# Will this change to a Trainium2 kernel pass its check?

The kernel runs 3 model parts in a row (ditl, mixerb, mamba370) on the 8 cores of one Trainium2 chip. It is written with Tile and Bass and kept as a source tree under src/, which a build step joins into one file. The check builds it, runs it in the instruction-level simulator with the race detector on, and compares the outputs with a reference. The source before the change passes.

## The change

~~~diff
--- a/src/common/consts.py
+++ b/src/common/consts.py
@@ -1,7 +1,7 @@
 import numpy as np
 from concourse import mybir
 ALU = mybir.AluOpType
-NEVER = -1e30
+NEVER = -(2.0**100)
 EPSILONS = (1e-6, 1e-5)
 def dram(nc):
     return nc.inline_tensor(np.eye(256, dtype=np.float32), name="const_eye")
--- a/src/common/memory_map.py
+++ b/src/common/memory_map.py
@@ -98,6 +98,7 @@
 _put("y0_rows_a", [128, 2, 1024], BF16, "fin", "end")
 _put("ht", [128, 2, 768], BF16, "tok0", "tok1", at=BUFFERS["w_mod_a"][0])
 _put("u", [128, 3, 768], BF16, "tok0", "tok1")
+_put("tu_root", [128, 2, 384], BF16, "tok0", "tok1")
 _put("x1m", [128, 2, 768], BF16, "tok0", "sum1")
 _put("xc", [128, 2, 768], BF16, "chan0", "chan1")
 _put("hidm", [128, 3, 256], BF16, "chan0", "chan1")
--- a/src/common/mlp.py
+++ b/src/common/mlp.py
@@ -1,23 +1,23 @@
 from concourse import mybir
 ACTF = mybir.ActivationFunctionType
 N = 256
-def up_gelu(prog, sec, w, tiles, hid, bias, banks, ready=None, free=()):
+def up_gelu(prog, sec, w, tiles, hid, bias, banks, ready=None):
     nc, pe, act = prog.nc, prog.pe, prog.act
     outs = [prog.banks.f32(banks[m])[:, 0:N] for m in range(hid.shape[1])]
-    last, done = len(tiles) - 1, {}
+    order = [k for k, _ in ready] if ready else list(range(len(tiles)))
+    done = {}
     def step(m, k):
-        inst = nc.tensor.matmul(outs[m], w[:, k, m * 128 : (m + 1) * 128], tiles[k], start=k == 0, stop=k == last)
-        if k == last:
+        inst = nc.tensor.matmul(outs[m], w[:, k, m * 128 : (m + 1) * 128], tiles[k], start=k == order[0], stop=k == order[-1])
+        if k == order[-1]:
             done[m] = pe.up(inst)
     if ready:
-        for k in range(last + 1):
-            pe.after(ready[k])
+        for k, mark in ready:
+            pe.after(mark)
             for m in range(len(outs)):
-                pe.after(free[m] if k == 0 and m < len(free) else None)
                 step(m, k)
     else:
         for m in range(len(outs)):
-            for k in range(last + 1):
+            for k in range(len(tiles)):
                 step(m, k)
     made = []
     for m, out in enumerate(outs):
--- a/src/mixerb/channel_mix.py
+++ b/src/mixerb/channel_mix.py
@@ -5,7 +5,8 @@
     sb = prog.sb
     hc, hid = sb("hc"), sb("hidm")
     bias = sb("col_b")[:, B_UP[block] : B_UP[block] + 3]
-    made = up_gelu(prog, sec, sb(f"cu{block}"), [hc[:, ft, :] for ft in range(FT)], hid, bias, UP_BANKS, ready, (None, None, copied[0]))
+    prog.pe.after(copied[0])
+    made = up_gelu(prog, sec, sb(f"cu{block}"), [hc[:, ft, :] for ft in range(FT)], hid, bias, UP_BANKS, ready)
     down_parts(prog, sec, sb(f"cd{block}"), hid, sb(f"partm{block}"), made, DOWN, free=(copied[0], copied[1], None, made[0]))
     idle.table(prog, "exp")
     sec.hold(prog.pe, hc)
--- a/src/mixerb/channel_norm.py
+++ b/src/mixerb/channel_norm.py
@@ -1,49 +1,52 @@
 from concourse import mybir
 from src.common import idle
-from src.common.norms import inverse_root, root_and_shift, stats_from
-from src.mixerb.config import B_C, B_TD, EPS, FT, G_C, HALF, MEAN, RSTD, SHIFT, TURN_BANKS, VAR, WARM_BANK, X1_PAIRS
+from src.common.norms import inverse_root, stats_from
+from src.mixerb.config import B_C, B_TD, EPS, G_C, HALF, MEAN, RSTD, TURN_BANKS, VAR, WARM_BANK, X1_PAIRS
 ALU, ACTF = mybir.AluOpType, mybir.ActivationFunctionType
+ORDER = (4, 5, 0, 1, 2, 3)
 def normalize(prog, sec, block, mixed):
     nc, sb, banks = prog.nc, prog.sb, prog.banks
     pe, act, dve = prog.pe, prog.act, prog.dve
     x1, xc, hc, st, col = sb("x1m"), sb("xc"), sb("hc"), sb("stat3"), sb("col_b")
     wide = [banks.wide(p, HALF) for p in X1_PAIRS]
     halves = lambda t, j: t[:, j, :].rearrange("p (n f) -> p n f", n=2)
-    stats = []
+    rooted = []
     for j in range(2):
+        s = st[:, j, :]
         dve.after(mixed[j])
-        stats.append(stats_from(prog, [wide[j][:, 0, :], wide[j][:, 1, :]], st[:, j, :]))
-        if j == 0:
-            s = st[:, 0, :]
-            root = inverse_root(prog, s[:, RSTD : RSTD + 1], s[:, VAR : VAR + 1], EPS, stats[0])
-    shift = root_and_shift(prog, st[:, 1, :], EPS)
-    dve.after(root)
-    normed = [dve.up(nc.vector.tensor_scalar(halves(xc, 0), wide[0], s[:, MEAN : MEAN + 1], s[:, RSTD : RSTD + 1], ALU.subtract, ALU.mult))]
-    td_bias = [col[:, B_TD[block] + j : B_TD[block] + j + 1] for j in range(2)]
-    copied = [dve.up(nc.vector.tensor_scalar(halves(x1, 0), wide[0], td_bias[0], None, ALU.add))]
-    s = st[:, 1, :]
-    act.after(shift)
-    normed.append(act.up(nc.scalar.activation(halves(xc, 1), wide[1], ACTF.Identity, bias=s[:, SHIFT : SHIFT + 1], scale=s[:, RSTD : RSTD + 1])))
+        m = stats_from(prog, [wide[j][:, 0, :], wide[j][:, 1, :]], s)
+        rooted.append(inverse_root(prog, s[:, RSTD : RSTD + 1], s[:, VAR : VAR + 1], EPS, m))
     idle.table(prog, "gelu")
     idle.keep_warm(prog, sec, WARM_BANK, 14)
+    td_bias = [col[:, B_TD[block] + j : B_TD[block] + j + 1] for j in range(2)]
+    place = lambda ft: (TURN_BANKS[ft // 4], ft % 4 * 256)
     for j in range(2):
-        pe.after(normed[j])
-        for ft in range(FT):
-            c = ft % 3 * 256 + j * 128
-            inst = nc.tensor.transpose(banks.b16(TURN_BANKS[ft // 3])[:, c : c + 128], xc[:, j, ft * 128 : (ft + 1) * 128], sb("ident")[:])
-            if ft == 2:
-                half = pe.up(inst)
-        whole = pe.up(inst)
-    made = []
-    for ft in range(FT):
-        src = banks.b16(TURN_BANKS[ft // 3])[:, ft % 3 * 256 : (ft % 3 + 1) * 256]
-        gain, bias = col[:, G_C[block] + ft : G_C[block] + ft + 1], col[:, B_C[block] + ft : B_C[block] + ft + 1]
-        dve.after(half if ft == 0 else whole if ft == 3 else None)
-        made.append(dve.up(nc.vector.tensor_scalar(hc[:, ft, :], src, gain, bias, ALU.mult, ALU.add)))
-    dve.after(normed[1])
+        s = st[:, j, :]
+        dve.after(rooted[j])
+        m = dve.up(nc.vector.tensor_scalar(halves(xc, j), wide[j], s[:, MEAN : MEAN + 1], s[:, RSTD : RSTD + 1], ALU.subtract, ALU.mult))
+        pe.after(m)
+        if j == 0:
+            act.after(m)
+            copied = [act.up(nc.scalar.activation(halves(x1, 0), wide[0], ACTF.Identity, bias=td_bias[0]))]
+        for ft in ORDER:
+            bank, c = place(ft)
+            inst = nc.tensor.transpose(banks.b16(bank)[:, c + j * 128 : c + (j + 1) * 128], xc[:, j, ft * 128 : (ft + 1) * 128], sb("ident")[:])
+            if ft == ORDER[1]:
+                on_act = pe.up(inst)
+        turned = pe.up(inst)
+    act.after(on_act)
+    dve.after(turned)
+    made = {}
+    for ft in ORDER:
+        bank, c = place(ft)
+        src, scale, shift = banks.b16(bank)[:, c : c + 256], col[:, G_C[block] + ft : G_C[block] + ft + 1], col[:, B_C[block] + ft : B_C[block] + ft + 1]
+        if ft >= 4:
+            made[ft] = act.up(nc.scalar.activation(hc[:, ft, :], src, ACTF.Identity, bias=shift, scale=scale))
+        else:
+            made[ft] = dve.up(nc.vector.tensor_scalar(hc[:, ft, :], src, scale, shift, ALU.mult, ALU.add))
     copied.append(dve.up(nc.vector.tensor_scalar(halves(x1, 1), wide[1], td_bias[1], None, ALU.add)))
     sec.hold(pe, xc, sb("ident"))
     sec.hold(dve, xc, hc, col, x1, st, *banks.pairs)
-    sec.hold(act, xc, st, sb("eps"), *banks.pairs)
-    return made, copied
+    sec.hold(act, hc, col, st, sb("eps"), x1, banks.pair(TURN_BANKS[0] // 2), banks.pair(X1_PAIRS[0]))
+    return [(ft, made[ft]) for ft in (0, 4, 1, 2, 5, 3)], copied
 
--- a/src/mixerb/plan.py
+++ b/src/mixerb/plan.py
@@ -1,9 +1,9 @@
 from src.mixerb import channel_mix, channel_norm, sums, token_mix, token_norm
 def mix(prog, block, every):
     with prog.section(f"block{block}") as sec:
-        ready, read = token_norm.normalize(prog, sec, block, every)
+        ready, scaled = token_norm.normalize(prog, sec, block, every)
         token_mix.mix_bias(prog, sec, block)
-        mixed = token_mix.mix(prog, sec, block, every, ready, read)
+        mixed = token_mix.mix(prog, sec, block, every, ready, scaled)
         normed, copied = channel_norm.normalize(prog, sec, block, mixed)
         channel_mix.run(prog, sec, block, normed, copied)
     prog.exchange.scatter(f"partm{block}", prog.sb(f"partm{block}"))
--- a/src/mixerb/token_mix.py
+++ b/src/mixerb/token_mix.py
@@ -11,21 +11,20 @@
             for n in range(2):
                 nc.tensor.matmul(prog.banks.wide(m, HALF)[:, n, :], tu[:, j, m * 128 : (m + 1) * 128], bias[:, n * HALF : (n + 1) * HALF],
                                  start=j == 0, stop=False)
-def mix(prog, sec, block, every, ready, read):
+def mix(prog, sec, block, every, ready, scaled):
     nc, sb, banks = prog.nc, prog.sb, prog.banks
     pe, act = prog.pe, prog.act
-    h, u, tu, td = sb("ht"), sb("u"), sb(f"tu{block}"), sb(f"td{block}")
+    h, u, tu, td = sb("ht"), sb("u"), sb("tu_root"), sb(f"td{block}")
     sec.hold(pe, h, tu, td, u, every, sb("ident"))
     made = []
     up = lambda j, m, n: nc.tensor.matmul(banks.wide(m, HALF)[:, n, :], tu[:, j, m * 128 : (m + 1) * 128], h[:, j, n * HALF : (n + 1) * HALF],
                                           start=False, stop=j == 1)
-    pe.after(ready[0])
+    pe.after(ready[0], scaled)
     for m in range(3):
         for n in range(2):
             up(0, m, n)
-    pe.after(*read)
+    pe.after(ready[1])
     residual(prog, every, 0)
-    pe.after(ready[1])
     for m in range(3):
         up(1, m, 0)
         act.after(pe.up(up(1, m, 1)))
--- a/src/mixerb/token_norm.py
+++ b/src/mixerb/token_norm.py
@@ -3,30 +3,27 @@
 from src.common.norms import inverse_root, stats_from
 from src.common.store import turn_tile
 from src.mixerb.config import EPS, FT, HALF, MEAN, ROW_BANKS, RSTD, VAR, WARM_ROWS
-ALU = mybir.AluOpType
+ALU, ACTF = mybir.AluOpType, mybir.ActivationFunctionType
 D = FT * 128
 def normalize(prog, sec, block, every):
-    nc, sb, pe, dve = prog.nc, prog.sb, prog.pe, prog.dve
+    nc, sb, pe, act, dve = prog.nc, prog.sb, prog.pe, prog.act, prog.dve
     st, h, gain = sb("stat3"), sb("ht"), sb(f"g_t{block}")
     x = [prog.banks.b16(b)[:, 0:D] for b in ROW_BANKS]
     idle.keep_warm(prog, sec, WARM_ROWS, 10)
     turned = [pe.up(turn_tile(prog, prog.banks.b16(ROW_BANKS[j]), [every], j)) for j in range(2)]
-    rooted = []
+    ready = []
     for j in range(2):
         s = st[:, j, :]
         dve.after(turned[j])
         m = stats_from(prog, [x[j][:, 0:HALF], x[j][:, HALF:D]], s)
-        rooted.append(inverse_root(prog, s[:, RSTD : RSTD + 1], s[:, VAR : VAR + 1], EPS, m))
+        dve.after(m)
+        ready.append(dve.up(nc.vector.scalar_tensor_tensor(h[:, j, :], x[j], s[:, MEAN : MEAN + 1], gain[:], ALU.subtract, ALU.mult)))
+        act.after(inverse_root(prog, s[:, RSTD : RSTD + 1], s[:, VAR : VAR + 1], EPS, m))
+        scaled = act.up(nc.scalar.activation(sb("tu_root")[:, j, :], sb(f"tu{block}")[:, j, :], ACTF.Copy, scale=s[:, RSTD : RSTD + 1]))
     idle.table(prog, "gelu")
-    read, ready = [], []
-    for j in range(2):
-        s = st[:, j, :]
-        dve.after(rooted[j])
-        read.append(dve.up(nc.vector.tensor_scalar(h[:, j, :], x[j], s[:, MEAN : MEAN + 1], s[:, RSTD : RSTD + 1], ALU.subtract, ALU.mult)))
-        dve.after(read[j])
-        ready.append(dve.up(nc.vector.tensor_tensor(h[:, j, :], h[:, j, :], gain[:], ALU.mult)))
+    sec.hold(act, sb(f"tu{block}"), sb("tu_root"))
     sec.hold(pe, every, sb("ident"))
-    sec.hold(prog.act, st, sb("eps"))
+    sec.hold(act, st, sb("eps"))
     sec.hold(dve, st, h, gain)
-    return ready, read
+    return ready, scaled
 
~~~

## Review

The change adds a tile tu_root, moves work to the Activation engine and reorders waits. Which files make up the source tree, so that memory placement and waits can be followed?

~~~text
$ wc -l src/*
    1 src/NAME
  206 src/build.py
   27 src/common/arena.py
   14 src/common/banks.py
   48 src/common/consts.py
    4 src/common/elementwise.py
   34 src/common/exchange.py
    7 src/common/idle.py
   40 src/common/lanes.py
   13 src/common/loading.py
  145 src/common/memory_map.py
   57 src/common/mlp.py
   20 src/common/norms.py
   49 src/common/own_norm.py
   26 src/common/program.py
    9 src/common/softmax.py
   29 src/common/store.py
   28 src/common/stream.py
   59 src/ditl/attention.py
    8 src/ditl/config.py
   23 src/ditl/ffn.py
   28 src/ditl/finish.py
   20 src/ditl/fold.py
   35 src/ditl/loads.py
   46 src/ditl/mix.py
   51 src/ditl/mod.py
   38 src/ditl/norm1.py
    7 src/ditl/norm2.py
   27 src/ditl/own.py
   31 src/ditl/plan.py
   37 src/ditl/proj.py
   60 src/ditl/qkv.py
    8 src/main.py
   18 src/mamba370/config.py
   18 src/mamba370/conv.py
   62 src/mamba370/decay.py
   30 src/mamba370/loads.py
   52 src/mamba370/mixing.py
   22 src/mamba370/norm.py
   48 src/mamba370/out.py
   58 src/mamba370/plan.py
   35 src/mamba370/proj.py
   30 src/mamba370/setup.py
   12 src/mixerb/channel_mix.py
   48 src/mixerb/channel_norm.py
   13 src/mixerb/config.py
   20 src/mixerb/loads.py
   12 src/mixerb/plan.py
   28 src/mixerb/sums.py
   55 src/mixerb/token_mix.py
   31 src/mixerb/token_norm.py
   64 src/schedule.py
 1891 total
~~~

The listing showed the tree, with src/common/memory_map.py of 145 lines. How does _put in memory_map.py choose an offset?

~~~text
$ cat -n src/common/memory_map.py | sed -n '1,75p'
1	from concourse import mybir
2	ORDER = (
3	    "boot", "mod", "norm1", "qkv", "attn", "proj", "ffn", "fin",
4	    "tok0", "chan0", "sum0", "tok1", "chan1", "sum1",
5	    "min", "mixing", "mout", "msum", "end",
6	)
7	PHASE = {name: i for i, name in enumerate(ORDER)}
8	F32, BF16 = mybir.dt.float32, mybir.dt.bfloat16
9	SLAB = 212_000
10	BUFFERS = {}
11	_at = {"next": 0}
12	def _put(name, shape, dtype, born, dies, at=None):
13	    size = 4 if dtype == F32 else 2
14	    for d in shape[1:]:
15	        size *= d
16	    off = _at["next"] if at is None else at
17	    BUFFERS[name] = (off, shape, dtype, PHASE[born], PHASE[dies])
18	    _at["next"] = off + size + -size % 32
19	    return _at["next"]
20	_put("ident", [128, 128], BF16, "boot", "end", at=0)
21	_put("zeros", [128, 512], BF16, "boot", "end")
22	_put("steps", [128, 384], BF16, "boot", "end")
23	_put("mask3", [128, 384], BF16, "boot", "end")
24	_put("ones", [128, 128], BF16, "boot", "end")
25	_put("pick32", [128, 2, 32], F32, "boot", "boot")
26	_put("pick", [128, 2, 32], BF16, "boot", "end")
27	_put("b_v", [1, 128], BF16, "boot", "qkv")
28	_put("one", [1, 1], F32, "boot", "end")
29	_put("one_row", [1, 128], F32, "boot", "end")
30	_put("rms_row", [1, 1, 32], F32, "sum1", "sum1")
31	_put("ones_row", [1, 512], BF16, "boot", "end")
32	_put("vec_a", [22, 128], BF16, "boot", "attn")
33	_put("vec_m", [48, 128], BF16, "boot", "mod")
34	_put("vec_b", [78, 128], BF16, "boot", "attn")
35	_put("col_a", [128, 22], F32, "boot", "end")
36	_put("col_m", [128, 48], F32, "boot", "qkv")
37	_put("col_b", [128, 78], F32, "boot", "end")
38	_put("eps", [128, 2], F32, "boot", "end")
39	_put("heads", [128, 12], BF16, "boot", "end")
40	_put("skip", [128, 4], F32, "boot", "end")
41	_put("cond_in", [1, 128], BF16, "boot", "mod")
42	_put("cond", [128, 1], BF16, "mod", "mod")
43	_put("mod_mine_a", [128, 16], F32, "mod", "mod")
44	_put("mod_mine_b", [128, 32], F32, "mod", "mod")
45	_put("mod", [128, 48], F32, "norm1", "end")
46	_put("stat1", [128, 4, 20], F32, "norm1", "norm1")
47	_put("gated", [128, 2, 8], F32, "norm1", "end")
48	_put("shift2", [128, 8], BF16, "proj", "proj")
49	_put("b_up", [128, 4], F32, "proj", "ffn")
50	_put("cen", [128, 8, 32], F32, "proj", "end")
51	_put("sq", [128, 8, 32], BF16, "proj", "end")
52	_put("root", [128, 32], F32, "proj", "end")
53	_put("stat2", [128, 64], F32, "attn", "attn")
54	_put("w_mod_a", [128, 2048], BF16, "boot", "mod", at=11_776)
55	_put("w_mod_b", [128, 4096], BF16, "boot", "mod")
56	_put("w_q", [128, 8, 128], BF16, "boot", "qkv")
57	_put("w_k", [128, 8, 128], BF16, "boot", "qkv")
58	_put("w_v", [128, 8, 128], BF16, "boot", "qkv")
59	_put("w_o", [128, 8, 1024], BF16, "boot", "proj")
60	_put("w_up", [128, 8, 512], BF16, "boot", "ffn")
61	_put("w_dn", [128, 4, 1024], BF16, "boot", "sum0")
62	for _i in range(2):
63	    _put(f"g_t{_i}", [128, 768], BF16, "boot", "sum1")
64	    _put(f"b_t{_i}", [128, 768], BF16, "boot", "sum1")
65	    _put(f"tu{_i}", [128, 2, 384], BF16, "boot", "sum1")
66	    _put(f"td{_i}", [128, 3, 256], BF16, "boot", "sum1")
67	    _put(f"cu{_i}", [128, 6, 384], BF16, "boot", "sum1")
68	    _put(f"cd{_i}", [128, 3, 768], BF16, "boot", "sum1")
69	_put("w_in", [128, 8, 772], BF16, "boot", "min")
70	_put("w_om", [128, 2, 1024], BF16, "boot", "mout")
71	for _i in range(4):
72	    _x = _put(f"x{_i}", [128, 1024], BF16, "boot", "norm1", at=110_208 if _i == 0 else None)
73	_put("xh", [128, 4, 1024], BF16, "norm1", "norm1")
74	_put("hT", [128, 8, 512], BF16, "norm1", "qkv")
75	_put("qT", [128, 512], BF16, "qkv", "attn")
~~~

What do the remaining lines of memory_map.py place beside tu_root, and what lifetimes do they give?

~~~text
$ cat -n src/common/memory_map.py | sed -n '76,145p'
76	_put("kT", [128, 512], BF16, "qkv", "attn")
77	_put("val", [128, 4, 128], BF16, "qkv", "attn")
78	for _i in range(4):
79	    _put(f"prob{_i}", [128, 512], BF16, "attn", "attn")
80	for _i in range(4):
81	    _put(f"probT{_i}", [128, 4, 128], BF16, "attn", "attn")
82	for _i in range(2):
83	    _put(f"mix{_i}", [128, 128], BF16, "attn", "attn")
84	_put("xo", [64, 1024], BF16, "boot", "norm1")
85	_put("xoT", [128, 8, 64], F32, "norm1", "proj")
86	for _h in "ba":
87	    _put("mixT_" + _h, [128, 8, 32], BF16, "attn", "proj")
88	    _put("x1_" + _h, [128, 8, 32], F32, "proj", "sum1")
89	    _put("x1h_" + _h, [128, 8, 32], BF16, "proj", "proj")
90	    _put("h2_" + _h, [128, 8, 32], BF16, "proj", "ffn")
91	    _put("y0_" + _h, [128, 8, 32], BF16, "fin", "min")
92	_put("diag", [128, 18, 128], BF16, "boot", "mixing")
93	_put("ub", [128, 4, 260], BF16, "boot", "min")
94	for _h in "ba":
95	    _put("hid_" + _h, [128, 4, 256], BF16, "ffn", "sum0", at=_x - 8192 if _h == "b" else None)
96	    _put("part_" + _h, [128, 8, 8, 32], BF16, "ffn", "tok1")
97	_put("y0_rows_b", [128, 2, 1024], BF16, "fin", "tok1", at=BUFFERS["hT"][0])
98	_put("y0_rows_a", [128, 2, 1024], BF16, "fin", "end")
99	_put("ht", [128, 2, 768], BF16, "tok0", "tok1", at=BUFFERS["w_mod_a"][0])
100	_put("u", [128, 3, 768], BF16, "tok0", "tok1")
101	_put("x1m", [128, 2, 768], BF16, "tok0", "sum1")
102	_put("xc", [128, 2, 768], BF16, "chan0", "chan1")
103	_put("hidm", [128, 3, 256], BF16, "chan0", "chan1")
104	_put("hc", [128, 6, 256], BF16, "chan0", "chan1", at=BUFFERS["prob0"][0])
105	for _i in range(2):
106	    _put(f"partm{_i}", [128, 8, 6, 32], BF16, f"chan{_i}", f"sum{_i}")
107	_put("x2_own", [128, 6, 32], BF16, "sum0", "sum0")
108	_put("y1", [128, 6, 32], BF16, "sum1", "end")
109	_put("y1_rows", [128, 2, 768], BF16, "min", "end", at=BUFFERS["prob0"][0])
110	_put("stat3", [128, 2, 20], F32, "tok0", "chan1", at=BUFFERS["stat1"][0])
111	_put("uc", [128, 4, 256], BF16, "min", "mixing", at=BUFFERS["w_o"][0])
112	_put("rst", [128, 256], F32, "min", "min")
113	_put("tok", [128, 2], F32, "min", "min")
114	_put("gu", [128, 2, 256], F32, "min", "min")
115	_put("sg", [128, 2, 256], BF16, "min", "mixing")
116	for _n in ("dt_pre", "dt_low", "dt", "a", "neg_run"):
117	    _put(_n, [128, 2, 4], F32, "min", "mixing")
118	_put("a_parts", [128, 2, 2, 4], BF16, "min", "mixing")
119	_put("rate", [128, 4], F32, "min", "mixing")
120	_put("fade", [128, 4, 384], BF16, "min", "mixing")
121	_put("link", [128, 384], BF16, "min", "mixing")
122	_put("lf", [128, 4, 384], BF16, "mixing", "mixing")
123	_put("vdt", [128, 2, 256], BF16, "mixing", "mixing")
124	for _n in ("m2", "m2g", "sqm"):
125	    _put(_n, [128, 2, 256], BF16, "mixing", "mout")
126	_put("partu", [128, 8, 9, 32], BF16, "mout", "msum")
127	_put("rst2", [128, 32], F32, "msum", "msum")
128	_put("tmp2", [128, 8, 32], F32, "msum", "msum")
129	_put("y2", [128, 8, 32], BF16, "msum", "end")
130	for _n in ("00", "01", "10", "11"):
131	    _put("y2_rows" + _n, [128, 512], BF16, "end", "end", at=BUFFERS["w_o"][0] if _n == "00" else None)
132	_put("mod_all_a", [128, 8, 16], F32, "boot", "end", at=164_864)
133	_put("mod_all_b", [128, 8, 32], F32, "boot", "end")
134	for _h in "ba":
135	    _put("mix_all_" + _h, [128, 8, 32], BF16, "boot", "end")
136	    _put("h2_all_" + _h, [128, 8, 8, 32], BF16, "boot", "end")
137	    _put("part_all_" + _h, [128, 8, 8, 32], BF16, "boot", "end")
138	_put("y0_all_a", [128, 8, 8, 32], BF16, "boot", "end")
139	_put("y0_all_b", [128, 8, 6, 32], BF16, "boot", "end")
140	_put("y0_rest_b", [128, 8, 2, 32], BF16, "boot", "end")
141	_put("rms_all", [1, 1, 8, 32], F32, "boot", "end")
142	_put("partm_all", [128, 8, 6, 32], BF16, "boot", "end")
143	_put("x2_all", [128, 8, 6, 32], BF16, "boot", "end")
144	_put("y1_all", [128, 8, 6, 32], BF16, "boot", "end")
145	_put("partu_all", [128, 8, 9, 32], BF16, "boot", "end")
~~~

The chain from ht at 11776 gives ht to 14848, u to 19456, tu_root to 20992, x1m to 24064, xc to 27136 and hidm to 28672, which stays below w_o at 30208 (w_mod_a 4096, w_mod_b 8192 and three weights of 2048 bytes after 11776). How do the engine lanes count up and wait with after in lanes.py?

~~~text
$ cat -n src/common/lanes.py | sed -n '1,40p'
1	from concourse import mybir
2	ENGINES = ("pe", "act", "dve", "pool")
3	class Lane:
4	    def __init__(self, tc, name, engine):
5	        self.name, self.eng, self.n = name, engine, 0
6	        self.sem = tc.alloc_semaphore("lane_" + name)
7	    def up(self, inst):
8	        inst.then_inc(self.sem, 1)
9	        self.n += 1
10	        return (self, self.n)
11	    def after(self, *marks):
12	        for m in marks:
13	            if m is not None:
14	                self.eng.wait_ge(m[0].sem, m[1])
15	class Section:
16	    def __init__(self, prog, name):
17	        self.prog, self.name, self.done, self.held = prog, name, {}, []
18	    def __enter__(self):
19	        for lane in self.prog.lanes:
20	            lane.n = 0
21	        self.guard = self.prog.tc.tile_critical(name=self.name, done=self.done)
22	        self.guard.__enter__()
23	        return self
24	    def free(self, mark, *tensors):
25	        self.done.setdefault((mark[0].sem, mark[1]), []).extend(t[:] for t in tensors)
26	    def hold(self, lane, *tensors):
27	        self.held.append((lane, tensors))
28	    def loaded(self, sem, count, *tensors):
29	        self.done.setdefault((sem, count), []).extend(t[:] for t in tensors)
30	    def __exit__(self, kind, value, trace):
31	        if kind is None:
32	            for lane, tensors in [h for h in self.held if h[0].n]:
33	                self.free((lane, lane.n), *tensors)
34	            for lane in self.prog.lanes:
35	                if lane.n:
36	                    self.done.setdefault((lane.sem, lane.n), [])
37	        return self.guard.__exit__(kind, value, trace)
38	def make_lanes(tc):
39	    nc = tc.nc
40	    return [Lane(tc, n, e) for n, e in zip(ENGINES, (nc.tensor, nc.scalar, nc.vector, nc.gpsimd))]
~~~

How are PSUM banks and pairs defined in banks.py, and what does banks.pair(i) return?

~~~text
$ cat -n src/common/banks.py | sed -n '1,14p'
1	from concourse import mybir
2	F32, BF16 = mybir.dt.float32, mybir.dt.bfloat16
3	WORDS = 512
4	class Banks:
5	    def __init__(self, nc):
6	        self.pairs = [nc.alloc_psum_tensor(f"pair{i}", [128, 2 * WORDS], F32) for i in range(4)]
7	    def pair(self, i):
8	        return self.pairs[i]
9	    def f32(self, bank):
10	        return self.pairs[bank // 2][:, bank % 2 * WORDS : (bank % 2 + 1) * WORDS]
11	    def b16(self, bank):
12	        return self.f32(bank).bitcast(BF16)
13	    def wide(self, i, cols):
14	        return self.pairs[i][:].rearrange("p (b c) -> p b c", b=2)[:, :, :cols]
~~~

Which bank numbers does src/mixerb/config.py give to TURN_BANKS, X1_PAIRS, UP_BANKS, ROW_BANKS and WARM_BANK?

~~~text
$ cat -n src/mixerb/config.py | sed -n '1,13p'
1	EPS = 1e-6
2	FT = 6
3	OWN = 32
4	HALF = 384
5	BLOCKS = (0, 1)
6	G_C, B_C, B_UP, B_DN, B_TU = (0, 12), (6, 18), (24, 27), (30, 36), (42, 45)
7	B_TD = (74, 76)
8	MEAN, VAR, RSTD, SHIFT = 12, 13, 14, 16
9	ROW_BANKS, X1_PAIRS, TURN_BANKS = (6, 7), (3, 0), (2, 3)
10	WARM_ROWS = 0
11	WARM_BANK = 4
12	UP_BANKS, SUM_BANK = (4, 5, 6), 2
13	DOWN = ((7, (0, 1)), (0, (2, 3)), (1, (4,)), (4, (5,)))
~~~

In the old token_mix.py, which waits order the up product, the residual, the gelu and the down product?

~~~text
$ cat -n src/mixerb/token_mix.py | sed -n '1,55p'
1	from concourse import mybir
2	from src.common import idle
3	from src.mixerb.config import B_TU, HALF, X1_PAIRS
4	ACTF = mybir.ActivationFunctionType
5	def mix_bias(prog, sec, block):
6	    nc, sb, pe = prog.nc, prog.sb, prog.pe
7	    tu, bias = sb(f"tu{block}"), sb(f"b_t{block}")
8	    sec.hold(pe, tu, bias)
9	    for m in range(3):
10	        for j in range(2):
11	            for n in range(2):
12	                nc.tensor.matmul(prog.banks.wide(m, HALF)[:, n, :], tu[:, j, m * 128 : (m + 1) * 128], bias[:, n * HALF : (n + 1) * HALF],
13	                                 start=j == 0, stop=False)
14	def mix(prog, sec, block, every, ready, read):
15	    nc, sb, banks = prog.nc, prog.sb, prog.banks
16	    pe, act = prog.pe, prog.act
17	    h, u, tu, td = sb("ht"), sb("u"), sb(f"tu{block}"), sb(f"td{block}")
18	    sec.hold(pe, h, tu, td, u, every, sb("ident"))
19	    made = []
20	    up = lambda j, m, n: nc.tensor.matmul(banks.wide(m, HALF)[:, n, :], tu[:, j, m * 128 : (m + 1) * 128], h[:, j, n * HALF : (n + 1) * HALF],
21	                                          start=False, stop=j == 1)
22	    pe.after(ready[0])
23	    for m in range(3):
24	        for n in range(2):
25	            up(0, m, n)
26	    pe.after(*read)
27	    residual(prog, every, 0)
28	    pe.after(ready[1])
29	    for m in range(3):
30	        up(1, m, 0)
31	        act.after(pe.up(up(1, m, 1)))
32	        b = B_TU[block] + m
33	        made.append(act.up(nc.scalar.activation(u[:, m, :].rearrange("p (n f) -> p n f", n=2), banks.wide(m, HALF), ACTF.Gelu_apprx_tanh,
34	                                                bias=sb("col_b")[:, b : b + 1])))
35	    idle.table(prog, "exp")
36	    sec.hold(act, sb("col_b"), u)
37	    pe.after(made[0])
38	    residual(prog, every, 1)
39	    parts = [(j, n, banks.wide(X1_PAIRS[j], HALF)[:, n, :]) for j in range(2) for n in range(2)]
40	    mixed = []
41	    for m in range(3):
42	        pe.after(made[m])
43	        for j, n, out in parts:
44	            inst = nc.tensor.matmul(out, td[:, m, j * 128 : (j + 1) * 128], u[:, m, n * HALF : (n + 1) * HALF], start=False, stop=m == 2,
45	                                    skip_group_check=True)
46	            if m == 2 and n == 1:
47	                mixed.append(pe.up(inst))
48	    return mixed
49	def residual(prog, every, j):
50	    for n in range(2):
51	        out = prog.banks.wide(X1_PAIRS[j], HALF)[:, n, :]
52	        for ft in range(3):
53	            for q in range(4):
54	                prog.nc.tensor.matmul(out[32 * q : 32 * q + 32, ft * 128 : (ft + 1) * 128], every[:, 4 * j + q, 3 * n + ft, :], prog.sb("ident")[:],
55	                                      start=ft == 0, stop=False, skip_group_check=True)
~~~

In mlp.py, which waits do up_gelu and down_parts place, and what order of PE and Activation work results?

~~~text
$ cat -n src/common/mlp.py | sed -n '1,57p'
1	from concourse import mybir
2	ACTF = mybir.ActivationFunctionType
3	N = 256
4	def up_gelu(prog, sec, w, tiles, hid, bias, banks, ready=None, free=()):
5	    nc, pe, act = prog.nc, prog.pe, prog.act
6	    outs = [prog.banks.f32(banks[m])[:, 0:N] for m in range(hid.shape[1])]
7	    last, done = len(tiles) - 1, {}
8	    def step(m, k):
9	        inst = nc.tensor.matmul(outs[m], w[:, k, m * 128 : (m + 1) * 128], tiles[k], start=k == 0, stop=k == last)
10	        if k == last:
11	            done[m] = pe.up(inst)
12	    if ready:
13	        for k in range(last + 1):
14	            pe.after(ready[k])
15	            for m in range(len(outs)):
16	                pe.after(free[m] if k == 0 and m < len(free) else None)
17	                step(m, k)
18	    else:
19	        for m in range(len(outs)):
20	            for k in range(last + 1):
21	                step(m, k)
22	    made = []
23	    for m, out in enumerate(outs):
24	        act.after(done[m])
25	        made.append(act.up(nc.scalar.activation(hid[:, m, :], out, ACTF.Gelu_apprx_tanh, bias=bias[:, m : m + 1])))
26	    sec.hold(pe, w)
27	    for i, pair in enumerate(sorted({b // 2 for b in banks})):
28	        last = max(m for m in range(len(made)) if banks[m] // 2 == pair)
29	        sec.free(made[last], prog.banks.pair(pair))
30	    return made
31	def down_parts(prog, sec, w, hid, part, made, groups, whole=None, free=()):
32	    nc, pe, act, dve = prog.nc, prog.pe, prog.act, prog.dve
33	    last = hid.shape[1] - 1
34	    for m in range(last + 1):
35	        pe.after(made[m] if made else None)
36	        for i, (bank, tiles) in enumerate(groups):
37	            if m == 0 and i < len(free):
38	                pe.after(free[i])
39	            out = prog.banks.f32(bank)
40	            for k, ft in enumerate(tiles):
41	                inst = nc.tensor.matmul(out[:, k * N : (k + 1) * N], w[:, m, ft * 128 : (ft + 1) * 128], hid[:, m, :],
42	                                        start=m == 0 and k == 0, stop=m == last, skip_group_check=True)
43	            if m < last:
44	                continue
45	            ready = pe.up(inst)
46	            src = out[:, 0 : len(tiles) * N].rearrange("p (f r t) -> p f r t", f=len(tiles), r=8)
47	            dst = part[:, :, tiles[0] : tiles[-1] + 1, :].rearrange("p r f t -> p f r t")
48	            lane = (dve, act)[i % 2]
49	            lane.after(ready)
50	            lane.up(nc.vector.tensor_copy(dst, src) if lane is dve else nc.scalar.copy(dst, src))
51	            sec.hold(lane, prog.banks.pair(bank // 2), whole or part)
52	    sec.hold(pe, w, hid)
53	def add_up(prog, out, parts, begun=False):
54	    nc, pe = prog.nc, prog.pe
55	    for s in range(8):
56	        inst = nc.tensor.matmul(out, prog.sb("ident")[:], parts[:, s], start=s == 0 and not begun, stop=s == 7, skip_group_check=begun)
57	    return pe.up(inst)
~~~

Open hazards after these reads: tu_root and the shifted x1m over w_mod_b, xc over w_q and w_k, hidm over w_k and w_v; pair 3 rewritten by residual or by bank 6 in up_gelu; and act's pair holds. Which other lines of src use w_k or w_v, so that the tiles under the moved hidm can be followed?

~~~text
$ grep -rnE 'mask3|"steps"|w_k|w_v|w_q|w_mod_b|fade|link' src
src/ditl/loads.py:26:    mod, w = prog.sb("w_mod_b"), prog.ins["ditl_w_mod"]
src/ditl/loads.py:33:    out = {"ditl_" + n: (None, cores) for n in ("cond", "w_q", "w_k", "w_v", "w_up")}
src/ditl/qkv.py:34:            nc.tensor.matmul(k, sb("w_k")[:, ft, :], hT[:, ft, :], start=ft == 0, stop=ft == FT - 1)
src/ditl/qkv.py:35:            inst = nc.tensor.matmul(q, sb("w_q")[:, ft, :], hT[:, ft, :], start=ft == 0, stop=ft == FT - 1)
src/ditl/qkv.py:37:        sec.free(mq, sb("w_q"), sb("w_k"))
src/ditl/qkv.py:54:            inst = nc.tensor.matmul(out, hT[:, ft, j * 128 : (j + 1) * 128], sb("w_v")[:, ft, :], start=False, stop=ft == FT - 1)
src/ditl/qkv.py:56:    sec.free(m, hT, sb("w_v"), sb("b_v"), sb("ones_row"), prog.banks.pair(V_BANK // 2))
src/common/memory_map.py:22:_put("steps", [128, 384], BF16, "boot", "end")
src/common/memory_map.py:23:_put("mask3", [128, 384], BF16, "boot", "end")
src/common/memory_map.py:55:_put("w_mod_b", [128, 4096], BF16, "boot", "mod")
src/common/memory_map.py:56:_put("w_q", [128, 8, 128], BF16, "boot", "qkv")
src/common/memory_map.py:57:_put("w_k", [128, 8, 128], BF16, "boot", "qkv")
src/common/memory_map.py:58:_put("w_v", [128, 8, 128], BF16, "boot", "qkv")
src/common/memory_map.py:120:_put("fade", [128, 4, 384], BF16, "min", "mixing")
src/common/memory_map.py:121:_put("link", [128, 384], BF16, "min", "mixing")
src/common/consts.py:27:    steps, mask = sb("steps"), sb("mask3")
src/mamba370/mixing.py:5:def link(prog, sec, *ready):
src/mamba370/mixing.py:12:    return dve.up(nc.vector.tensor_copy(sb("link")[:], out[:, 0:384]))
src/mamba370/mixing.py:30:    return dve.up(nc.vector.tensor_tensor(sb("lf")[:, head, :], sb("fade")[:, head, :], sb("link")[:], ALU.mult))
src/mamba370/decay.py:31:    parts, step, out = sb("a_parts"), sb("steps"), prog.banks.f32(RUN_BANK)
src/mamba370/decay.py:46:    parts, step, out = sb("a_parts"), sb("steps"), prog.banks.f32(DECAY_BANKS[head % 2])
src/mamba370/decay.py:49:    nc.tensor.matmul(out[:, 0:384], sb("ident")[:], sb("mask3")[:], start=True, stop=False)
src/mamba370/decay.py:54:    sec.hold(pe, sb("mask3"), sb("ident"))
src/mamba370/decay.py:56:def fade(prog, head, *ready):
src/mamba370/decay.py:58:    src, out, neg = prog.banks.f32(DECAY_BANKS[head % 2]), sb("fade"), sb("neg_run")
src/mamba370/plan.py:29:        linked = mixing.link(prog, sec, silu[GET], silu[PUT], m_neg)
src/mamba370/plan.py:33:        fades = [decay.fade(prog, h, spread[h], m_neg) for h in (0, 1)]
src/mamba370/plan.py:35:            spread.append(decay.spread(prog, sec, h, fades[h - 2]))
src/mamba370/plan.py:36:            fades.append(decay.fade(prog, h, spread[h]))
src/mamba370/plan.py:37:        lf = [mixing.weights(prog, h, fades[h], linked) for h in range(HEADS)]
src/mamba370/plan.py:49:                                "fade", "link", "lf", "vdt", "m2", "m2g", "sqm", "diag", "col_b", "ident")]
~~~

w_q, w_k and w_v are freed by PE in qkv.py lines 37 and 56. Where do the docs give the section's rules, in particular for done?

~~~text
$ grep -rnE 'done=|tile_critical' docs
(library or docs, not printed)
~~~

The grep pointed to docs/trainium-docs/programming-models/02-tile.md lines 118 to 160: which coverage must done give?

~~~text
$ cat -n docs/trainium-docs/programming-models/02-tile.md | sed -n '118,172p'
(library or docs, not printed)
~~~

In qkv.py, does the PE mark behind sec.free cover the last reads of w_k and w_v, over which hidm now lies from 27136 to 28672?

~~~text
$ cat -n src/ditl/qkv.py | sed -n '22,60p'
22	                act.after(made[6] if ft == 7 else None)
23	                made.append(act.up(nc.scalar.activation(hT[:, ft, :], src, ACTF.Identity, bias=shift, scale=scale)))
24	            else:
25	                made.append(dve.up(nc.vector.tensor_scalar(hT[:, ft, :], src, scale, shift, ALU.mult, ALU.add)))
26	        sec.free(made[3], banks.pair(0))
27	        sec.free(made[1], banks.pair(0))
28	        sec.free(made[7], banks.pair(1))
29	        sec.free(made[5], banks.pair(1))
30	        idle.keep_warm(prog, sec, WARM_BANK, 6)
31	        q, k = banks.f32(Q_BANK), banks.f32(K_BANK)
32	        for ft in range(FT):
33	            pe.after(made[ft])
34	            nc.tensor.matmul(k, sb("w_k")[:, ft, :], hT[:, ft, :], start=ft == 0, stop=ft == FT - 1)
35	            inst = nc.tensor.matmul(q, sb("w_q")[:, ft, :], hT[:, ft, :], start=ft == 0, stop=ft == FT - 1)
36	        mq = pe.up(inst)
37	        sec.free(mq, sb("w_q"), sb("w_k"))
38	        values(prog, sec, (0, 1))
39	        for made_last in (made[6], made[7]):
40	            sec.free(made_last, hT)
41	        act.after(mq)
42	        m = act.up(nc.scalar.activation(sb("kT")[:], k, ACTF.Identity, bias=col[:, B_K : B_K + 1]))
43	        sec.free(m, sb("kT"), sb("mod"), col, banks.pair(K_BANK // 2))
44	        dve.after(mq)
45	        m = dve.up(nc.vector.tensor_scalar(sb("qT")[:], q, col[:, B_Q : B_Q + 1], QK_SCALE, ALU.add, ALU.mult))
46	        sec.free(m, sb("qT"), sb("mod"), col, banks.pair(Q_BANK // 2))
47	def values(prog, sec, tiles):
48	    nc, sb, pe = prog.nc, prog.sb, prog.pe
49	    hT, v = sb("hT"), prog.banks.f32(V_BANK)
50	    for j in tiles:
51	        out = v[:, j * 128 : (j + 1) * 128]
52	        nc.tensor.matmul(out, sb("ones_row")[0:1, 0:128], sb("b_v")[:], start=True, stop=False)
53	        for ft in range(FT):
54	            inst = nc.tensor.matmul(out, hT[:, ft, j * 128 : (j + 1) * 128], sb("w_v")[:, ft, :], start=False, stop=ft == FT - 1)
55	    m = pe.up(inst)
56	    sec.free(m, hT, sb("w_v"), sb("b_v"), sb("ones_row"), prog.banks.pair(V_BANK // 2))
57	    return m
58	def copy_values(prog, ready):
59	    prog.dve.after(ready)
60	    return prog.dve.up(prog.nc.vector.tensor_copy(prog.sb("val")[:].rearrange("p j c -> p (j c)"), prog.banks.f32(V_BANK)))
~~~

02-tile.md says that, at the edges of a section with done=, Tile orders accesses to tensors that alloc_sbuf_tensor_at placed on shared bytes under different names, and that listing true done values is up to the kernel; qkv.py lines 34 to 37 and 54 to 56 mark the last PE reads of w_k and w_v in program order. Does the changed kernel pass?

## Verdict

1. The change folds rstd into tu_root, moves copied[0] and hc tiles 4 and 5 to act, reorders the channel sum and alters NEVER.
2. Memory: tu_root takes 19456 to 20992; x1m, xc and hidm end at 28672, below w_o at 30208. The map gives the weights beneath lifetimes that end by qkv, and Tile orders aliases at section edges.
3. Algebra: rstd belongs to the contracted token row, so scaling tu equals scaling h; mix_bias keeps the unscaled tu. PE waits for scaled, the last act count, which covers both j.
4. Pair 3: residual(0) formerly waited for read; ready[1] is now the last DVE read of x. Bank 6 is rewritten after pe.after(copied[0]), bank 7 after the same wait, bank 0 after copied[1].
5. Turn banks: tiles 0 to 3 fill 1024 bf16 columns of bank 2, tiles 4 and 5 lie in bank 3. on_act and turned are taken at j=1. The order (0, 4, 1, 2, 5, 3) visits each tile once, with start at 0 and stop at 3.
6. Marks: act holds x1, hc and pairs 1 and 3; up_gelu and down_parts cover pairs 2 and 0. tu and tu_root are held by act and PE.
7. No wait cycle appears.
8. The weightiest risk is bf16 rounding of tu_root against an unread tolerance; it likely stays comparable to the removed rounding of h.

Forecast: passes.

## The check

~~~text
tile_stack_ditl_mixerb_mamba370.py: 50 modules, 1737 lines
Relative error of output 0 in the simulator: 2.345e-03
Relative error of output 1 in the simulator: 5.201e-03
Relative error of output 2 in the simulator: 6.734e-03
1 passed
~~~

## What the pass rests on

The check passed with relative errors up to 6.734e-03 on the three outputs, which answers whether the kernel passes. The wait on scaled in token_mix.py is the one in mix that names the act writes of tu_root. How does the check report its removal?

The mark scaled is the act count after the Copy that writes tu_root for j=1, and through act order it covers j=0 as well. PE reads tu_root in the up product. Without the mark, PE waits there for ready[0], a DVE count reached from the bn_aggr result without any wait on Ln, Exp or Copy. The up product for j=0 should then likely read tu_root before act has written it, at bytes last written through w_mod_b, so the check should report an uninitialized or conflicting read.

~~~diff
--- a/src/mixerb/token_mix.py
+++ b/src/mixerb/token_mix.py
@@ -19,7 +19,7 @@
     made = []
     up = lambda j, m, n: nc.tensor.matmul(banks.wide(m, HALF)[:, n, :], tu[:, j, m * 128 : (m + 1) * 128], h[:, j, n * HALF : (n + 1) * HALF],
                                           start=False, stop=j == 1)
-    pe.after(ready[0], scaled)
+    pe.after(ready[0])
     for m in range(3):
         for n in range(2):
             up(0, m, n)
~~~

A bad read of tu_root by a PE matmul in block0, in the line of up in token_mix.py, is likely reported as uninitialized or potentially conflicting; a RaceCondition on tu_root is the less likely form.

~~~text
tile_stack_ditl_mixerb_mamba370.py: 50 modules, 1737 lines
E   concourse.bass_interp.WorkerRaceCondition: Worker process crashed during simulation: 1 (exit code 1), 2 (exit code 1), 3 (exit code 1), 5 (exit code 1), 6 (exit code 1), 7 (exit code 1), 8 (exit code 1)
E   Worker 1 raised bass_rust.RaceCondition: Single-core race (core 0)
E   READ(timed_kernel/tu_root_191) without proper synchronization with prior op WRITE(timed_kernel/tu_root_191) which is Activation instruction #60, but this READ is only synchronized with Activation instructions through #57.
E   Prior Instruction I-1477 : ACT Activation wait:S[stream_sp0]>=80 out=[dt.bfloat16@timed_kernel/tu_root_191_set:[[768, 128], [1, 384]]] in=[dt.bfloat16@timed_kernel/tu0_138_set:[[768, 128], [1, 384]], 0, dt.float32@timed_kernel/stat3_201_set+14:[[40, 128], [1, 1]], 0] func=ActivationFunctionType.Copy  update:S[lane_act]++1 layer=timed_kernel
E   Current Instruction I-1505 :  PE Matmult wait:S[lane_dve]>=85 out=[dt.float32@pair0_set:[[1024, 128], [1, 384]]] in=[dt.bfloat16@timed_kernel/ht_189_set:[[1536, 128], [1, 384]], dt.bfloat16@timed_kernel/tu_root_191_set:[[768, 128], [1, 128]]] start_tensor_calc=False stop_tensor_calc=False tile_size=(128, 128) tile_position=(0, 0)  layer=timed_kernel
E   Prior WRITE AP: PhysicalAccessPattern(ap=[[768, 128], [1, 384]], offset=0, dtype=dt.bfloat16, dynamic_ap_info=None, memref='timed_kernel/tu_root_191', memsetref='timed_kernel/tu_root_191_set', shape_register=None, bass_ap=None)
E   Current READ AP: PhysicalAccessPattern(ap=[[768, 128], [1, 128]], offset=0, dtype=dt.bfloat16, dynamic_ap_info=None, memref='timed_kernel/tu_root_191', memsetref='timed_kernel/tu_root_191_set', shape_register=None, bass_ap=None)
E   Shadow view of prior WRITE:1001
E   Shadow view of current READ:437
E   Prior Instruction Traceback:
E     File "test_sim_stack_ditl_mixerb_mamba370.py", line 1161, in test_tile_stack_ditl_mixerb_mamba370
E       _rtest()
E     File "test_sim_stack_ditl_mixerb_mamba370.py", line 867, in test_tile_stack_ditl_mixerb_mamba370
E       _ret = tile_stack_ditl_mixerb_mamba370_kernel(tc, ins, outs)
E     File "src/main.py:8, in tile_stack_ditl_mixerb_mamba370_kernel
E       schedule__run(tc, ins, outs)
E     File "src/schedule.py:34, in schedule__run
E       mixerb_plan__mix(prog, 0, sb("y0_all_b"))
E     File "src/mixerb/plan.py:4, in mixerb_plan__mix
E       ready, scaled = mixerb_token_norm__normalize(prog, sec, block, every)
E     File "src/mixerb/token_norm.py:22, in mixerb_token_norm__normalize
E       scaled = act.up(nc.scalar.activation(sb("tu_root")[:, j, :], sb(f"tu{block}")[:, j, :], mixerb_token_norm__ACTF.Copy, scale=s[:, mixerb_config__RSTD : mixerb_config__RSTD + 1]))
E   Current Instruction Traceback:
E     File "test_sim_stack_ditl_mixerb_mamba370.py", line 1161, in test_tile_stack_ditl_mixerb_mamba370
E       _rtest()
E     File "test_sim_stack_ditl_mixerb_mamba370.py", line 867, in test_tile_stack_ditl_mixerb_mamba370
E       _ret = tile_stack_ditl_mixerb_mamba370_kernel(tc, ins, outs)
E     File "src/main.py:8, in tile_stack_ditl_mixerb_mamba370_kernel
E       schedule__run(tc, ins, outs)
E     File "src/schedule.py:34, in schedule__run
E       mixerb_plan__mix(prog, 0, sb("y0_all_b"))
E     File "src/mixerb/plan.py:6, in mixerb_plan__mix
E       mixed = mixerb_token_mix__mix(prog, sec, block, every, ready, scaled)
E     File "src/mixerb/token_mix.py:25, in mixerb_token_mix__mix
E       up(0, m, n)
E     File "src/mixerb/token_mix.py:20, in <lambda>
E       up = lambda j, m, n: nc.tensor.matmul(banks.wide(m, mixerb_config__HALF)[:, n, :], tu[:, j, m * 128 : (m + 1) * 128], h[:, j, n * mixerb_config__HALF : (n + 1) * mixerb_config__HALF],
E   caused by RuntimeError: in instruction I-1505: OpDebugInfo(OpDebugInfoData { op_name: None, tensorizer_id: None, filename: Some("tile_stack_ditl_mixerb_mamba370.py"), lineno: Some(1587), bass_funcname: Some("mixerb_token_mix__mix.<locals>.<lambda>"), kernel_name: Some("test_tile_stack_ditl_mixerb_mamba370:timed_kernel"), 
E   (The other workers' errors are in this exception's `raised`, and on stderr.)
1 failed
~~~

## Why

In src/mixerb/token_mix.py, PE waits for ready[0] and scaled before up(0, m, n). The mark ready[0] follows the DVE write of ht for j=0; scaled is the lane_act count after the last Copy into tu_root in src/mixerb/token_norm.py. The changed kernel passed. With scaled removed, worker 1 raised RaceCondition: the PE read of tu_root was synchronized with Activation instructions only through #57, while the write was #60. The runs do not isolate the memory placement, the copied waits, the new tile order or NEVER.

The verdict was right. The try's forecast slipped in expecting the read before the act write; the error names that write as the prior instruction.

In these runs the up product held where PE's waits covered the section's own writes of its operands, and failed where the wait for the act-written tu_root was gone.

Read before the verdict: src/common/memory_map.py:1-75, src/common/memory_map.py:76-145, src/common/lanes.py:1-40, src/common/banks.py:1-14, src/mixerb/config.py:1-13, src/mixerb/token_mix.py:1-55, src/common/mlp.py:1-57, docs/trainium-docs/programming-models/02-tile.md:118-172, src/ditl/qkv.py:22-60.
